# Will this change to a Trainium2 kernel pass its check?

The kernel runs 3 model parts in a row (ditl, santa, persimmon) on the 8 cores of one Trainium2 chip. It is written with Tile and Bass and kept as a source tree under src/, which a build step joins into one file. The check builds it, runs it in the instruction-level simulator with the race detector on, and compares the outputs with a reference. The source before the change passes.

## The change

~~~diff
--- a/src/common/exchange.py
+++ b/src/common/exchange.py
@@ -1,4 +1,6 @@
-from src.common.types import ADD
+from concourse import mybir
+from concourse.replica_groups import get_cc_xor_peer_info
+from src.common.types import CORES
 class Due:
     total = {}
 def _land(cc, slot, inc, wait, acquire, sources=()):
@@ -12,7 +14,12 @@
 def scatter(cc, slot, dst, src, pattern, wait=True, acquire=None, **sizes):
     inc = cc.remote_dma_broadcast_einops(dst, src, remote_sem=cc.sems[slot], rearrange=pattern, sizes=sizes or None)
     _land(cc, slot, inc, wait, dst if acquire is None else acquire)
-def reduce(cc, slot, dst, src, pattern, **sizes):
-    inc = cc.remote_dma_broadcast_einops(dst, src, remote_sem=cc.sems[slot], reduce=pattern, op=ADD, sizes=sizes or None)
-    _land(cc, slot, inc, True, dst, [src])
+def to_core_0(env, cc, slot, dst, src):
+    for arm in env.tc.SwitchCoreId([mybir.EngineType.Pool], n=128):
+        rank = arm.logical % CORES
+        peers = [get_cc_xor_peer_info(arm.logical - rank + r, r, node_id_4=arm.node_id_4) for r in range(CORES)]
+        to = peers[rank]
+        cc.remote_dma(dst[rank], src, remote_sem=cc.sems[slot], pid=to.peer_pid, routing_id=to.peer_routing_id, dma_engine_mask=to.peer_dma_mask)
+        if rank == 0:
+            cc.wait_inc(cc.sems[slot], sum(p.peer_dma_mask.bit_count() for p in peers), acquire=[dst])
 
--- a/src/santa/layer.py
+++ b/src/santa/layer.py
@@ -56,7 +56,7 @@
 def add_up(env, cc, slot, g, nb, which):
     m = env.santa
     y = ffn.add_up(env, m, g, nb, which, env.persimmon.work if g else None)
-    exchange.gather(cc, slot, env.y1[g][nb], y, "R p f -> S R p f")
+    exchange.to_core_0(env, cc, slot, env.y1[g][nb], y)
 def store(env, g, nb):
     cols = slice(nb * 512, (nb + 1) * 512)
     env.nc.sync.dma_start(out=env.outs[1][384 * g : 384 * g + 384, cols].rearrange("(r i) f -> r i f", i=48), in_=env.y1[g][nb])
~~~

## Review

The change replaces the gather in add_up of src/santa/layer.py with a new to_core_0 in src/common/exchange.py, and drops reduce and the ADD import. What does the present exchange.py hold, and how do _land, gather and scatter count and wait on their semaphore slots?

~~~text
$ cat -n src/common/exchange.py | sed -n '1,40p'
1	from src.common.types import ADD
2	class Due:
3	    total = {}
4	def _land(cc, slot, inc, wait, acquire, sources=()):
5	    key = (id(cc), slot)
6	    Due.total[key] = Due.total.get(key, 0) + inc
7	    if wait:
8	        cc.wait_inc(cc.sems[slot], Due.total.pop(key), acquire=[acquire], acquire_for_writing=list(sources))
9	def gather(cc, slot, dst, src, pattern, wait=True, acquire=None):
10	    inc = cc.remote_dma_broadcast_einops(dst, src, remote_sem=cc.sems[slot], repeat=pattern)
11	    _land(cc, slot, inc, wait, dst if acquire is None else acquire)
12	def scatter(cc, slot, dst, src, pattern, wait=True, acquire=None, **sizes):
13	    inc = cc.remote_dma_broadcast_einops(dst, src, remote_sem=cc.sems[slot], rearrange=pattern, sizes=sizes or None)
14	    _land(cc, slot, inc, wait, dst if acquire is None else acquire)
15	def reduce(cc, slot, dst, src, pattern, **sizes):
16	    inc = cc.remote_dma_broadcast_einops(dst, src, remote_sem=cc.sems[slot], reduce=pattern, op=ADD, sizes=sizes or None)
17	    _land(cc, slot, inc, True, dst, [src])
~~~

exchange.py lines 4-8 keep a running count per collective object and slot, and, where wait is set, announce the total on cc.sems[slot] with wait_inc, on every core, with acquire of the destination. Where in src/ are the exchange functions, y1, SwitchCoreId and the semaphore slots used, so that the other users of the same slot can be listed?

~~~text
$ grep -rnE 'exchange\.|\by1\b|SwitchCoreId|\.sems|exchange import|import exchange|add_up|store\(' src
src/ditl/layer.py:31:        exchange.gather(cc, 0, m.z0[:], m.part0[:], "R i f -> S R (i f)")
src/ditl/layer.py:49:                    exchange.scatter(cc, 1, dst[rows, h], own[rows].rearrange("p s (g i) -> p s g i", g=2), "R p S g i -> S p g R i", wait=last, acquire=dst[:])
src/ditl/layer.py:51:                    exchange.scatter(cc, 2, dst[rows, h], own[rows], "R p S t -> S p R t", wait=last, acquire=dst[:])
src/ditl/layer.py:53:        exchange.scatter(cc, 3, m.v[:, :, :, 0:64], m.vo[:].rearrange("p s (h f) -> p s h f", h=2), "R p S h f -> S p R h f", acquire=m.v[:])
src/ditl/layer.py:62:            exchange.scatter(cc, 5, m.mixes[:, :, g, :], mix[:], "R p (S i) -> S p R i", wait=g == 1, acquire=m.mixes[:])
src/ditl/layer.py:64:        exchange.gather(cc, 4, m.z1[:], m.part1[:], "R i f -> S R (i f)")
src/ditl/layer.py:83:    exchange.gather(cc, slot, env.y0_all[:, :, :], m.y[:], "R p f -> S R p f")
src/ditl/layer.py:84:def store(env, parts):
src/common/section.py:20:    s = Section(env.sems[which], done)
src/common/stream.py:9:        self.sems = [env.tc.alloc_semaphore(f"slot{i}") for i in range(SLOTS + 3)]
src/common/stream.py:26:        parts, done, sem = srcs(t), {}, self.sems[slot]
src/common/env.py:6:        self.sems = [[tc.alloc_semaphore(f"{e}{i}") for e in ENGINES] for i in range(2)]
src/common/env.py:9:        self.y1 = [self.nc.dram_tensor(f"y1_{g}", [4, 8, 48, 512], BF16) for g in range(2)]
src/common/exchange.py:8:        cc.wait_inc(cc.sems[slot], Due.total.pop(key), acquire=[acquire], acquire_for_writing=list(sources))
src/common/exchange.py:10:    inc = cc.remote_dma_broadcast_einops(dst, src, remote_sem=cc.sems[slot], repeat=pattern)
src/common/exchange.py:13:    inc = cc.remote_dma_broadcast_einops(dst, src, remote_sem=cc.sems[slot], rearrange=pattern, sizes=sizes or None)
src/common/exchange.py:16:    inc = cc.remote_dma_broadcast_einops(dst, src, remote_sem=cc.sems[slot], reduce=pattern, op=ADD, sizes=sizes or None)
src/santa/layer.py:1:from src.common import exchange, warm
src/santa/layer.py:23:        exchange.gather(cc, 0, m.xs1[:], m.xt[:, 1], "R p k i -> S p R k i")
src/santa/layer.py:25:        exchange.gather(cc, 2, m.kvs[:], m.kv[:], "R p k t -> S p R k t")
src/santa/layer.py:26:        exchange.gather(cc, 1, m.xs0[:], m.xt[:, 0], "R p k i -> S p R k i")
src/santa/layer.py:40:            exchange.scatter(cc, 3, m.mixes[:, :, :, 64 * g : 64 * g + 48], mix[:], "R p h (S i) -> S p R h i", wait=g == 0, acquire=m.mixes[:])
src/santa/layer.py:46:        exchange.gather(cc, 0, m.h2s1[:], m.h2[:, 1], "R p k i -> S p R k i")
src/santa/layer.py:55:    exchange.scatter(cc, slot, getattr(m, f"z{nb}")[:], part[:], "R (S i) t f -> S (R i) t f", i=16)
src/santa/layer.py:56:def add_up(env, cc, slot, g, nb, which):
src/santa/layer.py:58:    y = ffn.add_up(env, m, g, nb, which, env.persimmon.work if g else None)
src/santa/layer.py:59:    exchange.gather(cc, slot, env.y1[g][nb], y, "R p f -> S R p f")
src/santa/layer.py:60:def store(env, g, nb):
src/santa/layer.py:62:    env.nc.sync.dma_start(out=env.outs[1][384 * g : 384 * g + 384, cols].rearrange("(r i) f -> r i f", i=48), in_=env.y1[g][nb])
src/santa/layer.py:67:    landing = [m.h2s0[:], m.z0[:], m.z1[:], m.z2[:], m.z3[:], env.y1[1][0:2]]
src/santa/layer.py:73:                exchange.gather(cc, 6, m.h2s0[:], m.h2[:, 0], "R p k i -> S p R k i")
src/santa/layer.py:74:        ditl.store(env, (0,))
src/santa/layer.py:79:                ditl.store(env, (2,))
src/santa/layer.py:83:                add_up(env, cc, 2 + nb, 1, nb - 2, nb % 2)
src/santa/layer.py:86:    with tc.collective(replica_groups=ALL, shared_outs=[c.hs[:], env.y1[1][2:4], m.z0[:], m.z1[:]], sems=5) as cc:
src/santa/layer.py:89:        ditl.store(env, (1, 3))
src/santa/layer.py:90:        add_up(env, cc, 1, 1, 2, 1)
src/santa/layer.py:91:        add_up(env, cc, 2, 1, 3, 0)
src/santa/layer.py:107:        store(env, 1, 0)
src/santa/layer.py:110:        store(env, 1, 1)
(58 lines in all)
~~~

env.y1 is a DRAM tensor pair of shape [4, 8, 48, 512] (src/common/env.py line 9), and layer.py lines 83, 90 and 91 call add_up; no exchange.reduce call was listed. Which add_up and store calls run, in which collective and with which slots?

~~~text
$ cat -n src/santa/layer.py | sed -n '74,125p'
74	        ditl.store(env, (0,))
75	        for nb in range(4):
76	            down(env, cc, nb, 1, nb)
77	            stream.pause()
78	            if nb == 0:
79	                ditl.store(env, (2,))
80	            else:
81	                persimmon.load_projection(env, nb - 1)
82	            if nb > 1:
83	                add_up(env, cc, 2 + nb, 1, nb - 2, nb % 2)
84	def block_0(env):
85	    tc, m, c, stream = env.tc, env.santa, env.persimmon, env.stream
86	    with tc.collective(replica_groups=ALL, shared_outs=[c.hs[:], env.y1[1][2:4], m.z0[:], m.z1[:]], sems=5) as cc:
87	        ffn.up(env, m, 0, 0, env.b_up)
88	        stream.pause()
89	        ditl.store(env, (1, 3))
90	        add_up(env, cc, 1, 1, 2, 1)
91	        add_up(env, cc, 2, 1, 3, 0)
92	        ffn.up(env, m, 0, 1, env.b_up)
93	        stream.pause()
94	        persimmon.load_values(env, (0,))
95	        persimmon.norm(env)
96	        persimmon.share(env, cc, 0)
97	        ffn.up(env, m, 0, 2, env.b_up)
98	        stream.pause()
99	        ffn.up(env, m, 0, 3, env.b_up)
100	        stream.pause()
101	        persimmon.project(env)
102	        persimmon.load_values(env, (1, 2))
103	        persimmon.rotate(env)
104	        down(env, cc, 3, 0, 0)
105	        stream.pause()
106	        persimmon.load_output(env)
107	        store(env, 1, 0)
108	        down(env, cc, 4, 0, 1)
109	        stream.pause()
110	        store(env, 1, 1)
111	        store(env, 1, 2)
112	        persimmon.score(env)
113	    with tc.collective(replica_groups=ALL, shared_outs=[c.mixes[:], c.ys[:], m.z2[:], m.z3[:], env.y1[0][:, :, :, :]], sems=8) as cc:
114	        down(env, cc, 2, 0, 2)
115	        stream.pause()
116	        store(env, 1, 3)
117	        persimmon.weigh(env)
118	        persimmon.mix(env, cc, 0)
119	        add_up(env, cc, 4, 0, 0, 0)
120	        down(env, cc, 3, 0, 3)
121	        stream.pause()
122	        add_up(env, cc, 5, 0, 1, 1)
123	        store(env, 0, 0)
124	        persimmon.output(env, cc, 1)
125	        add_up(env, cc, 6, 0, 2, 0)
~~~

Lines 86-125 of layer.py show add_up on slots 1 and 2 in the first block_0 collective and on slots 4, 5 and 6 in the second. The new arm uses cc.remote_dma inside env.tc.SwitchCoreId. Which Python files of lib/concourse define or wrap SwitchCoreId and remote_dma?

~~~text
$ grep -rnE 'def SwitchCoreId|def remote_dma\b|SwitchCoreId\(|\.remote_dma\(' lib/concourse
(library or docs, not printed)
~~~

grep in lib pointed to tile.py lines 1108 and 2623. What does the wrapper remote_dma there record for source and destination, and what does it increment?

~~~text
$ cat -n lib/concourse/tile.py | sed -n '1085,1164p'
(library or docs, not printed)
~~~

tile.py lines 1108-1139 show remote_dma checks the destination against shared_outs by tensor name and carries remote_sem. Open hazards: arrival counts, early reads of env.y1 on cores without a wait, release of y, slot reuse. _land in exchange.py calls cc.wait_inc with acquire and acquire_for_writing. Where in tile.py is the collective class with wait_inc, acquire, shared_outs and the semaphore accounting?

~~~text
$ grep -rnE 'wait_inc|acquire_for_writing|shared_outs|class .*Collective' lib/concourse/tile.py
(library or docs, not printed)
~~~

grep in tile.py pointed to lines 727-801 for wait_inc. What does it count, what does it hold, and what happens on an arm that makes no wait while other arms raise the slot?

~~~text
$ cat -n lib/concourse/tile.py | sed -n '725,804p'
(library or docs, not printed)
~~~

tile.py lines 754-760 show arms may announce different totals and the join pads the others. A further hazard: layer.py line 90 makes add_up the first send of its collective, and tile.py line 1136 takes an entry barrier wait once. How does _entry_barrier_wait_once behave inside a switch arm?

~~~text
$ grep -rnE '_entry_barrier_wait_once|_waited_on_every_path|_entry_waited|_from_here|def _touch|def _sent|_core_id_arm_body|_announced' lib/concourse/tile.py
(library or docs, not printed)
~~~

Lines 60-62 of layer.py copy env.y1 into env.outs[1] in a function without a core condition. Do the pages in docs/ say what an unwritten DRAM tensor holds in the simulator, and which core's outputs the check compares?

~~~text
$ grep -rnE '[Cc]ore 0|core 0'"'"'s|uninitiali[sz]ed|unwritten|NaN|nan-filled|compares|outputs of' docs
(library or docs, not printed)
~~~

Those docs lines did not settle the compared core. grep in tile.py pointed to lines 1308-1426. Does _entry_barrier_wait_once give the barrier wait to each arm or only to the first?

~~~text
$ cat -n lib/concourse/tile.py | sed -n '1375,1454p'
(library or docs, not printed)
~~~

tile.py lines 1416-1429 give the barrier wait once per basic block, so each arm that sends has its own. Does bass_interp.py fill unwritten DRAM with NaN, and does it refuse reads of non-finite or uninitialised DRAM?

~~~text
$ grep -rnE 'require_finite|require_nnan|isfinite|isnan|np\.nan|[Uu]ninit|fill_nan|nan_fill|never written|unwritten' lib/concourse/bass_interp.py
(library or docs, not printed)
~~~

bass_interp.py lines 5033-5034 show require_finite and require_nnan default to True. Two points are still open: what an unwritten DRAM tensor holds, and whether the finite check reaches DMA copies. Which lines of the simulator's Python file treat dram initial contents, NaN and finite checks?

~~~text
$ grep -rnE '[Nn]a[Nn]\b|non-finite|poison|0xff.*fill|fill.*0xff|np\.empty|np\.zeros|np\.full' lib/concourse/bass_interp.py
(library or docs, not printed)
~~~

bass_interp.py lines 1276-1315 show that the shared memories, except those of kind Pointer and those served by the caller's own arrays, are filled with byte 0xFF, a NaN in BF16. Whether the finite check reaches DMA copies stays open. The masks are also open. Does the changed kernel fail on NaN in the y1 copies?

## Verdict

1. The change replaces the gather of layer.py line 59, which wrote env.y1[g][nb] on each core, with a send to core 0 and a wait in rank 0's arms.
2. Before, _land (exchange.py lines 4-8) held each core's later reads of y1 until the arrivals.
3. Counts: the sum in rank 0's arms adds the bit counts of the peers' masks. tile.py lines 756-760 let arms announce different totals, padded at the join. The self mask was not read; this stays open.
4. Slots: in layer.py lines 74-125 add_up takes 4, 5, then 1, 2, then 4 to 6, and these lines show no other direct use there; later lines were not printed. persimmon.share and mix receive slot 0 and persimmon.output slot 1, of collectives where add_up does not take those.
5. Entry barrier: tile.py lines 1416-1429 give it per basic block, so each sending arm has it, which closes the first-send hazard at line 90.
6. Release of y: by tile.py lines 1119-1122 Tile assigns a completion semaphore where local_sem names none, as here. ffn.add_up was not read; open.
7. The heaviest risk: store (lines 60-62) has no core condition, so cores 1 to 7 copy y1 that nothing wrote there. bass_interp.py lines 1276-1315 fill shared memories, except those of kind Pointer and the caller's own arrays, with 0xFF, a NaN in BF16, and y1 is likely among them; require_finite and require_nnan default to True (5033-5034). Whether that check reaches DMA copies, and which core's outputs are compared, is open. It likely fires: NaN or inf.

Forecast: NaN or inf.

## The check

~~~text
tile_stack_ditl_santa_persimmon.py: 50 modules, 1718 lines
E   concourse.bass_interp.WorkerFailure: Worker process crashed during simulation: 2 (exit code 1), 3 (exit code 1), 4 (exit code 1), 5 (exit code 1), 6 (exit code 1), 7 (exit code 1), 8 (exit code 1)
E   Worker 2 raised bass_rust.NonfiniteError: y1_1 has 12288 nan elements, 100%
E   caused by RuntimeError: in instruction I-4205: OpDebugInfo(OpDebugInfoData { op_name: None, tensorizer_id: None, filename: Some("tile_stack_ditl_santa_persimmon.py"), lineno: Some(936), bass_funcname: Some("persimmon_out__base"), kernel_name: Some("test_tile_stack_ditl_santa_persimmon:timed_kernel"), 
E   (The other workers' errors are in this exception's `raised`, and on stderr.)
1 failed
~~~

## Finding the cause

Worker 2 raised NonfiniteError: y1_1 has 12288 nan elements, 100%, so the open question is answered: a copy of unwritten DRAM is checked. Which lines of check.log name the failing instruction, its source line and the other workers' errors, and any core 0 trouble?

~~~text
$ grep -rnE 'NonfiniteError|layer.py|y1_|Worker|raised|store|lineno|shard|compare' check.log
6:Worker: 1, cores: [0]
7:Worker: 2, cores: [1]
8:Worker: 3, cores: [2]
9:Worker: 4, cores: [3]
10:Worker: 5, cores: [4]
11:Worker: 6, cores: [5]
12:Worker: 7, cores: [6]
13:Worker: 8, cores: [7]
16:Worker 8 failed:
17:RuntimeError: in instruction I-4205: OpDebugInfo(OpDebugInfoData { op_name: None, tensorizer_id: None, filename: Some("tile_stack_ditl_santa_persimmon.py"), lineno: Some(936), bass_funcname: Some("persimmon_out__base"), kernel_name: Some("test_tile_stack_ditl_santa_persimmon:timed_
33:bass_rust.NonfiniteError: y1_1 has 12288 nan elements, 100%
34:Worker 2 failed:
35:RuntimeError: in instruction I-4205: OpDebugInfo(OpDebugInfoData { op_name: None, tensorizer_id: None, filename: Some("tile_stack_ditl_santa_persimmon.py"), lineno: Some(936), bass_funcname: Some("persimmon_out__base"), kernel_name: Some("test_tile_stack_ditl_santa_persimmon:timed_
51:bass_rust.NonfiniteError: y1_1 has 12288 nan elements, 100%
52:Worker 7 failed:
53:RuntimeError: in instruction I-4205: OpDebugInfo(OpDebugInfoData { op_name: None, tensorizer_id: None, filename: Some("tile_stack_ditl_santa_persimmon.py"), lineno: Some(936), bass_funcname: Some("persimmon_out__base"), kernel_name: Some("test_tile_stack_ditl_santa_persimmon:timed_
69:bass_rust.NonfiniteError: y1_1 has 12288 nan elements, 100%
70:Worker 4 failed:
71:RuntimeError: in instruction I-4205: OpDebugInfo(OpDebugInfoData { op_name: None, tensorizer_id: None, filename: Some("tile_stack_ditl_santa_persimmon.py"), lineno: Some(936), bass_funcname: Some("persimmon_out__base"), kernel_name: Some("test_tile_stack_ditl_santa_persimmon:timed_
87:bass_rust.NonfiniteError: y1_1 has 12288 nan elements, 100%
88:Worker 6 failed:
89:RuntimeError: in instruction I-4205: OpDebugInfo(OpDebugInfoData { op_name: None, tensorizer_id: None, filename: Some("tile_stack_ditl_santa_persimmon.py"), lineno: Some(936), bass_funcname: Some("persimmon_out__base"), kernel_name: Some("test_tile_stack_ditl_santa_persimmon:timed_
105:bass_rust.NonfiniteError: y1_1 has 12288 nan elements, 100%
106:Worker 3 failed:
107:RuntimeError: in instruction I-4205: OpDebugInfo(OpDebugInfoData { op_name: None, tensorizer_id: None, filename: Some("tile_stack_ditl_santa_persimmon.py"), lineno: Some(936), bass_funcname: Some("persimmon_out__base"), kernel_name: Some("test_tile_stack_ditl_santa_persimmon:timed
123:bass_rust.NonfiniteError: y1_1 has 12288 nan elements, 100%
124:Worker 5 failed:
125:RuntimeError: in instruction I-4205: OpDebugInfo(OpDebugInfoData { op_name: None, tensorizer_id: None, filename: Some("tile_stack_ditl_santa_persimmon.py"), lineno: Some(936), bass_funcname: Some("persimmon_out__base"), kernel_name: Some("test_tile_stack_ditl_santa_persimmon:timed
[cut]
~~~

store in layer.py lines 60-62 has no core condition; a patch could put a branch on SP there. Which lines in lib use a switch over SP or a dma_start in a core arm, and how is tc.If written for one engine?

~~~text
$ grep -rnE 'SwitchCoreId\(|SwitchCoreId\(\[|EngineType\.SP\]|tc\.If\(' lib/concourse
(library or docs, not printed)
~~~

_simulate_on_multi_core_sim begins at bass2jax.py line 1824. After the run, what does it do with each core's output buffers, and does it check them for finite values?

~~~text
$ cat -n lib/concourse/bass2jax.py | sed -n '1824,1884p'
(library or docs, not printed)
~~~

check.log names workers 2 to 8 with the same y1_1 error and no error of worker 1, and bass2jax.py lines 1846-1861 show no check of outputs after the run. The grep pointed to subchip_allgather.py line 181. Which engines does that switch dispatch, and what do its arms issue?

~~~text
$ cat -n lib/concourse/kernels/custom_comms/subchip_allgather.py | sed -n '165,240p'
(library or docs, not printed)
~~~

A branch on SP could instead use the partition id from main.py line 21. Which lines of the stub describe tc.If, tc.Switch and their engine dispatch, and does any of them forbid them under manual_schedule?

~~~text
$ grep -rnE 'def (If|Switch|_switch_core_id_arms|Else)\b|class (ManualScheduleGuard|Tile.*If.*)|bypass' lib/concourse/tile_rust.pyi
(library or docs, not printed)
~~~

The log names persimmon_out__base at the failing instruction; store in src/santa/layer.py lines 60-62 reads y1 too, and src/common/exchange.py was altered by the change. What are the exact present lines of exchange.py that a patch can build on?

~~~text
$ cat -n src/common/exchange.py | sed -n '1,40p'
1	from concourse import mybir
2	from concourse.replica_groups import get_cc_xor_peer_info
3	from src.common.types import CORES
4	class Due:
5	    total = {}
6	def _land(cc, slot, inc, wait, acquire, sources=()):
7	    key = (id(cc), slot)
8	    Due.total[key] = Due.total.get(key, 0) + inc
9	    if wait:
10	        cc.wait_inc(cc.sems[slot], Due.total.pop(key), acquire=[acquire], acquire_for_writing=list(sources))
11	def gather(cc, slot, dst, src, pattern, wait=True, acquire=None):
12	    inc = cc.remote_dma_broadcast_einops(dst, src, remote_sem=cc.sems[slot], repeat=pattern)
13	    _land(cc, slot, inc, wait, dst if acquire is None else acquire)
14	def scatter(cc, slot, dst, src, pattern, wait=True, acquire=None, **sizes):
15	    inc = cc.remote_dma_broadcast_einops(dst, src, remote_sem=cc.sems[slot], rearrange=pattern, sizes=sizes or None)
16	    _land(cc, slot, inc, wait, dst if acquire is None else acquire)
17	def to_core_0(env, cc, slot, dst, src):
18	    for arm in env.tc.SwitchCoreId([mybir.EngineType.Pool], n=128):
19	        rank = arm.logical % CORES
20	        peers = [get_cc_xor_peer_info(arm.logical - rank + r, r, node_id_4=arm.node_id_4) for r in range(CORES)]
21	        to = peers[rank]
22	        cc.remote_dma(dst[rank], src, remote_sem=cc.sems[slot], pid=to.peer_pid, routing_id=to.peer_routing_id, dma_engine_mask=to.peer_dma_mask)
23	        if rank == 0:
24	            cc.wait_inc(cc.sems[slot], sum(p.peer_dma_mask.bit_count() for p in peers), acquire=[dst])
~~~

The stores stand on nc.sync, the SP queue, which main.py line 20 puts under manual_schedule. Which lines of src/ issue on nc.sync or use env.pid?

~~~text
$ grep -rnE 'nc\.sync|env\.pid|bass\.ds|tc\.If|tc\.Switch|engines\.SP' src
src/ditl/layer.py:10:    for i, (p, n, rows) in enumerate(tokens.own_rows(env.ins["ditl_x"], env.pid)):
src/ditl/layer.py:11:        (nc.sync, nc.scalar)[i % 2].dma_start(out=m.x[p : p + n, :], in_=rows)
src/ditl/layer.py:86:        env.nc.sync.dma_start(out=rows.rearrange("i r f -> r i f"), in_=env.y0_all[:, p : p + n, :])
src/ditl/mod.py:9:        env.nc.sync.dma_start(out=m.bgate[:, g, :], in_=env.ins["ditl_b_mod"][first : first + 1024].unsqueeze(0))
src/main.py:20:        stack.enter_context(tc.manual_schedule(engines={engines.PE, engines.DVE, engines.Pool, engines.SP}))
src/main.py:21:        env.pid = nc.partition_id([engines.SP, engines.Activation])
src/common/tokens.py:6:    return [(p, n, x[bass.ds(pid * step + t, n), :]) for p, t, n, step in RUNS]
src/common/stream.py:18:            self.env.nc.sync.wait_ge(self.gate, self.held)
src/common/stream.py:19:            self.env.nc.sync.nop().then_inc(self.paused, 1)
src/common/stream.py:30:                self.env.nc.sync.wait_ge(self.gate, self.held)
src/common/stream.py:32:                self.env.nc.sync.dma_start(out=view, in_=src).then_inc(sem, 16)
src/common/exchange.py:18:    for arm in env.tc.SwitchCoreId([mybir.EngineType.Pool], n=128):
src/santa/layer.py:62:    env.nc.sync.dma_start(out=env.outs[1][384 * g : 384 * g + 384, cols].rearrange("(r i) f -> r i f", i=48), in_=env.y1[g][nb])
src/santa/fold.py:8:        nc.sync.dma_start(out=m.ga[:, i], in_=env.ins[name][:].rearrange("(h p k) -> p h k", p=128, k=8))
src/santa/fold.py:11:        pack.load(nc.sync, name, env.ins["santa_" + name])
src/santa/out.py:7:    bias.load(env.nc.sync, m.brow, halves)
src/persimmon/layer.py:41:    env.nc.sync.dma_start(out=env.outs[2][:, :], in_=env.persimmon.ys[:].rearrange("p r f -> p (r f)"))
src/persimmon/prepare.py:7:        nc.sync.dma_start(out=m.bias[:, i, :], in_=broadcast(ins[f"persimmon_b_{n}"], 256, 48))
src/persimmon/prepare.py:8:    nc.sync.dma_start(out=m.bo[:], in_=broadcast(ins["persimmon_b_o"], 256, 48))
src/persimmon/prepare.py:10:        nc.sync.dma_start(out=m.gb[:, i, :], in_=ins[n][:].rearrange("(p k) -> p k", k=16))
src/persimmon/prepare.py:12:        nc.sync.dma_start(out=m.gains[:, i, :], in_=broadcast(ins[n], 64, 48))
src/persimmon/prepare.py:14:        nc.sync.dma_start(out=m.angle[:, i, :], in_=ins[n][:, :].broadcast_to([48, cfg.ROPE]))
src/persimmon/out.py:6:    half = (env.pid % 2) * 256
src/persimmon/out.py:7:    env.nc.sync.dma_start(out=m.xr[:], in_=env.y1[1][bass.ds(env.pid // 2, 1), 7, :, bass.ds(half, 256)].squeeze(0))
~~~

No If or Switch rule under manual_schedule was shown. src/persimmon/out.py lines 6-7 show a second reader: every core reads its own env.y1[1][pid // 2, 7], 48 by 256 or 12288 elements, and the log names persimmon_out__base. Where is base called relative to the stores?

~~~text
$ grep -rnE 'out\.base|def base|\bbase\(|def (score|weigh|output|finish|mix|project|rotate|share|load_output)\b|out\.[a-z_]+\(env' src/persimmon
src/persimmon/layer.py:14:def load_output(env):
src/persimmon/layer.py:19:def share(env, cc, slot):
src/persimmon/layer.py:21:def project(env):
src/persimmon/layer.py:24:    out.base(env, m)
src/persimmon/layer.py:25:def rotate(env):
src/persimmon/layer.py:27:def score(env):
src/persimmon/layer.py:32:def weigh(env):
src/persimmon/layer.py:34:def mix(env, cc, slot):
src/persimmon/layer.py:36:def output(env, cc, slot):
src/persimmon/layer.py:38:    out.run(env, m)
src/persimmon/layer.py:40:def finish(env):
src/persimmon/out.py:5:def base(env, m):
~~~

The log's instruction matches out.py lines 6-7 by element count, 48 times 256, and by function name. What does persimmon/layer.py do in output and the steps around it, and where does the read of y1[1] stand among the SP transfers?

~~~text
$ cat -n src/persimmon/layer.py | sed -n '1,60p'
1	from src.common import exchange
2	from src.persimmon import keys, ln, out, plan, prepare, proj, scores, softmax, values, weights
3	from src.persimmon import rotate as turns
4	def load(env):
5	    m = env.persimmon = env.arena.table("c", plan.TABLE)
6	    prepare.load(env, m)
7	    prepare.coefficients(env, m)
8	def turn_keys(env, part):
9	    keys.turn(env, env.persimmon, part)
10	def load_projection(env, i):
11	    weights.projection(env, i)
12	def load_values(env, js):
13	    weights.values(env, js)
14	def load_output(env):
15	    weights.out(env)
16	def norm(env):
17	    m = env.santa
18	    ln.run(env, env.persimmon, (m.y0, m.y1, m.y2, m.y3))
19	def share(env, cc, slot):
20	    exchange.gather(cc, slot, env.persimmon.hs[:], env.persimmon.h[:], "R p k t -> S p R k t")
21	def project(env):
22	    m = env.persimmon
23	    proj.run(env, m)
24	    out.base(env, m)
25	def rotate(env):
26	    turns.run(env, env.persimmon)
27	def score(env):
28	    m = env.persimmon
29	    turns.place(env, m)
30	    scores.run(env, m)
31	    softmax.run(env, m)
32	def weigh(env):
33	    values.run(env, env.persimmon)
34	def mix(env, cc, slot):
35	    exchange.gather(cc, slot, env.persimmon.mixes[:], env.persimmon.mix[:], "R p k t -> S p R k t")
36	def output(env, cc, slot):
37	    m = env.persimmon
38	    out.run(env, m)
39	    exchange.gather(cc, slot, m.ys[:], m.y[:], "R p f -> S p R f")
40	def finish(env):
41	    env.nc.sync.dma_start(out=env.outs[2][:, :], in_=env.persimmon.ys[:].rearrange("p r f -> p (r f)"))
~~~

persimmon/layer.py line 24 calls out.base in project, layer.py line 101, ahead of the stores at lines 107-111, so the logged failure is that read of y1[1]; the later stores are not shown. The earlier grep pointed to tile_rust.pyi lines 865-871. Does the stub limit which engines a core switch may dispatch?

~~~text
$ cat -n lib/concourse/tile_rust.pyi | sed -n '855,885p'
(library or docs, not printed)
~~~

tile_rust.pyi lines 871-873 type the engines of a core switch as a sequence and state no limit there, so whether an SP switch schedules here is still open. Two readers of y1 were read: out.py line 7 on each core, and store. Does a gather for group 1, plus rank 0 stores for group 0, pass?

Workers 2 to 8, cores 1 to 7, raised NonfiniteError: y1_1 has 12288 nan elements, in persimmon_out__base. src/persimmon/out.py line 7 makes each core read row 7 of its own env.y1[1][pid // 2], 48 rows of 256 columns, which is 12288 elements; persimmon/layer.py line 24 calls it from project, santa/layer.py line 101, ahead of the first store of y1 at line 107. The changed line 59 of santa/layer.py sends y1 to core 0 for both groups, so on the other cores nothing wrote this memory, and the run found NaN in it. Group 1 therefore takes the gather again. Group 0 can go to core 0 alone, but store at lines 60-62 also reads y1[0] on each core, which likely raises the same error.

~~~diff
--- a/src/santa/layer.py
+++ b/src/santa/layer.py
@@ -1,5 +1,6 @@
+from concourse import mybir
 from src.common import exchange, warm
-from src.common.types import ALL
+from src.common.types import ALL, CORES
 from src.ditl import layer as ditl
 from src.persimmon import layer as persimmon
 from src.persimmon import weights as persimmon_weights
@@ -56,10 +57,19 @@
 def add_up(env, cc, slot, g, nb, which):
     m = env.santa
     y = ffn.add_up(env, m, g, nb, which, env.persimmon.work if g else None)
-    exchange.to_core_0(env, cc, slot, env.y1[g][nb], y)
+    if g:
+        exchange.gather(cc, slot, env.y1[g][nb], y, "R p f -> S R p f")
+    else:
+        exchange.to_core_0(env, cc, slot, env.y1[g][nb], y)
 def store(env, g, nb):
     cols = slice(nb * 512, (nb + 1) * 512)
-    env.nc.sync.dma_start(out=env.outs[1][384 * g : 384 * g + 384, cols].rearrange("(r i) f -> r i f", i=48), in_=env.y1[g][nb])
+    out = env.outs[1][384 * g : 384 * g + 384, cols].rearrange("(r i) f -> r i f", i=48)
+    if g:
+        env.nc.sync.dma_start(out=out, in_=env.y1[g][nb])
+    else:
+        for arm in env.tc.SwitchCoreId([mybir.EngineType.SP], n=128):
+            if arm.logical % CORES == 0:
+                env.nc.sync.dma_start(out=out, in_=env.y1[g][nb])
 def block_1(env):
     tc, m, stream = env.tc, env.santa, env.stream
     stream.hold()
~~~

The NaN error in y1_1 should go away, since each core again receives group 1, and cores 1 to 7 no longer copy y1_0. The check likely passes. The open risks are whether the build accepts the SP switch and whether the comparison also reads the outputs of cores 1 to 7.

~~~text
tile_stack_ditl_santa_persimmon.py: 50 modules, 1728 lines
Relative error of output 0 in the simulator: 2.339e-03
Relative error of output 1 in the simulator: 4.617e-03
Relative error of output 2 in the simulator: 4.890e-03
1 passed
~~~

The fix was run again with one part left out at a time (lines of the changed kernel):
- src/santa/layer.py:1: not needed, the check passes without it.
- src/santa/layer.py:2: needed; without it: E   NameError: name 'CORES' is not defined
- src/santa/layer.py:59: needed; without it: E   concourse.bass_interp.WorkerFailure: Worker process crashed during simulation: 2 (exit code 1), 3 (exit code 1), 4 (exit code 1), 5 (exit code 1), 6 (exit code 1), 7 (exit code 1), 8 (exit code 1)
- src/santa/layer.py:62: needed; without it: E   concourse.bass_interp.WorkerFailure: Worker process crashed during simulation: 2 (exit code 1), 3 (exit code 1), 4 (exit code 1), 5 (exit code 1), 6 (exit code 1), 7 (exit code 1), 8 (exit code 1)

What is left of the fix, which passes:

~~~diff
--- a/src/santa/layer.py
+++ b/src/santa/layer.py
@@ -1,5 +1,5 @@
 from src.common import exchange, warm
-from src.common.types import ALL
+from src.common.types import ALL, CORES
 from src.ditl import layer as ditl
 from src.persimmon import layer as persimmon
 from src.persimmon import weights as persimmon_weights
@@ -56,10 +56,19 @@
 def add_up(env, cc, slot, g, nb, which):
     m = env.santa
     y = ffn.add_up(env, m, g, nb, which, env.persimmon.work if g else None)
-    exchange.to_core_0(env, cc, slot, env.y1[g][nb], y)
+    if g:
+        exchange.gather(cc, slot, env.y1[g][nb], y, "R p f -> S R p f")
+    else:
+        exchange.to_core_0(env, cc, slot, env.y1[g][nb], y)
 def store(env, g, nb):
     cols = slice(nb * 512, (nb + 1) * 512)
-    env.nc.sync.dma_start(out=env.outs[1][384 * g : 384 * g + 384, cols].rearrange("(r i) f -> r i f", i=48), in_=env.y1[g][nb])
+    out = env.outs[1][384 * g : 384 * g + 384, cols].rearrange("(r i) f -> r i f", i=48)
+    if g:
+        env.nc.sync.dma_start(out=out, in_=env.y1[g][nb])
+    else:
+        for arm in env.tc.SwitchCoreId([mybir.EngineType.SP], n=128):
+            if arm.logical % CORES == 0:
+                env.nc.sync.dma_start(out=out, in_=env.y1[g][nb])
 def block_1(env):
     tc, m, stream = env.tc, env.santa, env.stream
     stream.hold()
~~~

## Why

The change sends each env.y1 block in src/santa/layer.py to core 0 alone, while cores 1 to 7 still read their own copies. In src/persimmon/out.py line 7 each core copies 48 by 256 elements of env.y1[1]; project does so at santa/layer.py line 101, ahead of the first store of y1 at line 107. Workers 2 to 8 crashed in persimmon_out__base with 12288 NaN elements in y1_1, which is 48 times 256.

The patch that passed gathers group 1 on each core, still sends group 0 to core 0, and stores group 0 in rank 0's arms alone. With line 59 or line 62 left out, workers 2 to 8 crashed again; the errors they raised were not printed.

In these runs the check failed where cores 1 to 7 copied blocks sent to core 0 alone.

Read before the verdict: src/common/exchange.py:1-40, src/santa/layer.py:74-125, lib/concourse/tile.py:1085-1164, lib/concourse/tile.py:725-804, lib/concourse/tile.py:1375-1454.
